# Will this change to a Trainium2 kernel pass its check?

The kernel runs 3 model parts in a row (pe, gru, lumina) on the 8 cores of one Trainium2 chip. It is written with Tile and Bass and kept as a source tree under src/, which a build step joins into one file. The check builds it, runs it in the instruction-level simulator with the race detector on, and compares the outputs with a reference. The source before the change passes.

## The change

~~~diff
--- a/src/common/banks.py
+++ b/src/common/banks.py
@@ -44,8 +44,8 @@
     ("early", (7,), "l_att", "l_att", ("l_row", "warm_att")),
     ("part", (0, 1, 2, 6), "l_wo", "l_wo", ()),
     ("sum", (7, 0), "l_wo", "l_wo", ("part",)),
-    ("rows1_early", (2,), "l_wo", "l_wo", ("part",)),
-    ("l_norm", (3, 4), "l_wo", "l_wo", ()),
+    ("rows1_early", (3,), "l_wo", "l_wo", ()),
+    ("l_norm", (3, 4), "l_wo", "l_wo", ("rows1_early",)),
     ("down_late", (5,), "l_wo", "l_wo", ()),
     ("shift2", (6,), "l_wo", "l_wo", ("part",)),
     ("warm_wo2", (6,), "l_wo", "l_wo", ("part", "shift2")),
--- a/src/lumina/attention.py
+++ b/src/lumina/attention.py
@@ -6,7 +6,6 @@
     nc, sb = k.nc, k.sb
     maxima, rows, probs, done = {}, {}, {}, {}
     turns[2].hold(k.pe)
-    k.pe.after(k.act, v)
     for h in range(HEADS):
         ps = sb.bank(BANKS_MAX[h])
         for t in range(TILES):
@@ -24,6 +23,7 @@
             inst = nc.tensor.matmul(ps[:, t * TOKENS : (t + 1) * TOKENS], lhsT=sb.l_ka[:, h, t * P : (t + 1) * P], rhs=sb.l_qa[:, h], start=True, stop=True)
         k.act.after(k.pe, k.pe.mark(inst))
         probs[h] = k.act.mark(nc.scalar.activation(out=sb.l_PT[:, h].rearrange("p t n -> p (t n)"), in_=ps, func=ACT.Exp, scale=SCALE))
+    k.pe.after(k.act, v)
     row(0)
     row(1)
     score(0)
--- a/src/lumina/enter.py
+++ b/src/lumina/enter.py
@@ -43,7 +43,7 @@
     return angles.spread(k, [(sb.l_angn[:, i], out[:, :].rearrange("p (c s b) -> p s c b", s=2, b=16)) for i, out in enumerate((sb.l_cosT, sb.l_sinT))])
 def blank_rows(k):
     k.pool.after(k.pool, k.pool.n)
-    k.pool.mark(k.nc.gpsimd.memset(k.sb.l_mix[64:128, 1], 0.0))
+    return k.pool.mark(k.nc.gpsimd.memset(k.sb.l_mix[64:128, 1], 0.0))
 def blank(k):
     nc, sb = k.nc, k.sb
     k.pool.after(k.pe, k.down_done)
--- a/src/lumina/layer.py
+++ b/src/lumina/layer.py
@@ -23,6 +23,7 @@
     mixed = attention.run(k, turns, v, early.seed, early.make, spare)
     early.keep()
     output.partials(k, mixed)
+    return mixed
 def middle(k, x, idle, fill):
     return output.finish(k, x, idle, fill)
 
--- a/src/lumina/plan.py
+++ b/src/lumina/plan.py
@@ -67,12 +67,4 @@
     ("l_y", V0 + 29696, (P, 12, 32), BF, "l_down", "end"),
     ("l_yn", V0 + 30464, (32, 1536), BF, "l_down", "end"),
 )
-AFTER_TRUNK = ("l_recv", "l_h2all", "l_rsall", "l_u", "l_bgu", "l_PT", "l_lnr", "l_rl", "l_m2", "l_send", "l_x2", "l_x2b", "l_c", "l_sq2", "l_rstd", "l_h2", "l_hid", "l_sg", "l_y", "l_yn", "g_yT")
-def trunk_use(rows):
-    return [row[0] for row in rows if row[0] not in AFTER_TRUNK]
-HEADS_USE = ("k_mats", "k_minus", "v_cols", "pe_x2", "pe_y0", "g_hT", "g_w_o", "g_b_o", "g_yT", "l_qa", "l_ka", "l_va", "l_m2", "l_PT", "l_lnr", "l_rl", "l_mix", "l_w_o", "l_send", "l_recv")
-END_USE = (
-    "k_mats", "k_eps", "v_cols", "w_dn_last", "pe_hid", "pe_x2", "pe_y0", "pe_y0n", "g_yT", "g_y1", "l_mod", "l_g2", "l_recv", "l_x2", "l_xT", "l_x2b", "l_c",
-    "l_sq2", "l_rstd", "l_h2", "l_h2all", "l_rsall", "l_w_gate", "l_w_up", "l_w_down", "l_sh2", "l_bgu", "l_u", "l_sg", "l_hid", "l_send", "l_y", "l_yn",
-)
 
--- a/src/schedule.py
+++ b/src/schedule.py
@@ -5,7 +5,7 @@
 from src.common.warm import warm
 from src.gru import layer as gru
 from src.gru.output import rows as rows_of
-from src.lumina import enter, fold, plan, project
+from src.lumina import enter, fold, project
 from src.lumina import layer as lumina
 from src.lumina import mlp as mlp_of_lumina
 from src.pe import layer as pe
@@ -17,7 +17,7 @@
     sb = k.sb
     y0, y0_last, y1 = Rows(k, "y0", 10, 768), Rows(k, "y0_last", 10, 256), Rows(k, "y1", 6, 768)
     y2 = [Rows(k, "y2a", 2, 768), Rows(k, "y2b", 2, 768)]
-    with passage(k, "trunk", plan.trunk_use(sb.rows), (), (y0, y1)):
+    with passage(k, "all", [row[0] for row in sb.rows], (y0, y1), (y0_last, *y2)):
         y, entry, angles = pe.run(k)
         angles.spread(k)
         ones, folded, y0_rows = enter.blank(k), fold.Fold(k), mlp.RowsOf(k, y, banks.of("rows0"))
@@ -37,29 +37,26 @@
         seventh.some(20)
         k.pe.after(k.act, narrow)
         project.seed(k, folded, (1,))
-        enter.blank_rows(k)
+        blanked = enter.blank_rows(k)
         k.x.arrived(k.pool, "nall")
         wide_rows, narrow_rows = (0, sb.pe_y0n[:, 0, 0:768], (k.act, wide)), (8, sb.pe_y0n[0:32, 1, 0:768], (k.act, narrow))
         k.x.to_first([y0.pieces(k, wide_rows, narrow_rows), y1.pieces(k, (4, sb.g_y1[0:32, 1], (k.act, last)))])
-        for out in (y0, y1):
-            out.sent(k)
         turns, v = project.run(k, folded, angles.mark, ones, seventh.some)
-    early = gru.Early(k, g)
-    with passage(k, "heads", plan.HEADS_USE):
-        lumina.weigh_heads(k, turns, v, early, lambda: mlp.output_chunk(k, y, 7, seventh.ps, seventh.mark))
-    shifted = []
-    sixth = mlp.LateChunk(k, 6, banks.of("down_late"), [(k.dve, k.dve.n)])
-    def send_early():
-        free = (k.act, k.act.n), (k.dve, k.dve.n)
-        mark = early.rows()
-        shifted.append(mlp_of_lumina.shift_columns(k, free))
-        sixth.some(16)
-        k.x.arrived(k.pool, "att1")
-        k.x.to_first([y1.pieces(k, (0, sb.g_y1[0:64, 0], mark))])
-    def send_rows(part, rows, *ready):
-        k.x.to_first([y2[part].pieces(k, (0, rows, *ready))])
-        y2[part].sent(k)
-    with passage(k, "end", plan.END_USE, (y0, y1), (y0_last, *y2)):
+        early, shifted = gru.Early(k, g), []
+        k.pe.after(k.pool, blanked)
+        mixed = lumina.weigh_heads(k, turns, v, early, lambda: mlp.output_chunk(k, y, 7, seventh.ps, seventh.mark))
+        sixth = mlp.LateChunk(k, 6, banks.of("down_late"), [(k.dve, mixed[2])])
+        def send_early():
+            free = (k.act, k.act.n), (k.dve, k.dve.n)
+            mark = early.rows()
+            sixth.some(16)
+            shifted.append(mlp_of_lumina.shift_columns(k, free))
+            k.pe.after(*mark)
+            k.x.arrived(k.pool, "att1")
+            k.x.to_first([y1.pieces(k, (0, sb.g_y1[0:64, 0], mark))])
+        def send_rows(part, rows, *ready):
+            k.x.to_first([y2[part].pieces(k, (0, rows, *ready))])
+            y2[part].sent(k)
         x2 = lumina.middle(k, x, send_early, sixth.some)
         mlp.output_chunk(k, y, 6, sixth.ps, sixth.mark)
         wide, narrow = mlp.late_rows(k, y, banks.of("rows0_late"))
~~~

## Review

The diff merges the trunk, heads and end passages in src/schedule.py into one, adds a PE wait on blanked between project.run and weigh_heads, and moves the PE wait on v inside src/lumina/attention.py. This look reads src/schedule.py to learn in which order the calls before and after the hunk run, and what the old passages enclosed.

~~~text
$ cat -n src/schedule.py | sed -n '1,80p'
1	from concourse import mybir
2	from src.common import banks, tables
3	from src.common.results import Rows
4	from src.common.sections import passage
5	from src.common.warm import warm
6	from src.gru import layer as gru
7	from src.gru.output import rows as rows_of
8	from src.lumina import enter, fold, plan, project
9	from src.lumina import layer as lumina
10	from src.lumina import mlp as mlp_of_lumina
11	from src.pe import layer as pe
12	from src.pe import mlp
13	def run(k):
14	    with k.tc.manual_schedule(engines={mybir.EngineType.SP}):
15	        stages(k)
16	def stages(k):
17	    sb = k.sb
18	    y0, y0_last, y1 = Rows(k, "y0", 10, 768), Rows(k, "y0_last", 10, 256), Rows(k, "y1", 6, 768)
19	    y2 = [Rows(k, "y2a", 2, 768), Rows(k, "y2b", 2, 768)]
20	    with passage(k, "trunk", plan.trunk_use(sb.rows), (), (y0, y1)):
21	        y, entry, angles = pe.run(k)
22	        angles.spread(k)
23	        ones, folded, y0_rows = enter.blank(k), fold.Fold(k), mlp.RowsOf(k, y, banks.of("rows0"))
24	        weights = lumina.Late(k)
25	        g, late = gru.run(k, entry, weights.beside, folded, angles.make)
26	        x, free = enter.norm_and_send(k, g, late, lambda: y0_rows.turn(range(3)))
27	        weights.behind()
28	        folded.scale()
29	        folded.weights()
30	        last = rows_of(k, sb.l_xT[:, 0:6], (k.dve, x), banks.of("rows1_late"), sb.g_y1[:, 1], k.act)
31	        y0_rows.turn(range(3, 6))
32	        wide, narrow = y0_rows.copy(slice(0, 768))
33	        for line, mark in free:
34	            k.pe.after(line, mark)
35	        project.seed(k, folded, (0,))
36	        seventh = mlp.LateChunk(k, 7, banks.of("down_last"), [(k.act, last)])
37	        seventh.some(20)
38	        k.pe.after(k.act, narrow)
39	        project.seed(k, folded, (1,))
40	        enter.blank_rows(k)
41	        k.x.arrived(k.pool, "nall")
42	        wide_rows, narrow_rows = (0, sb.pe_y0n[:, 0, 0:768], (k.act, wide)), (8, sb.pe_y0n[0:32, 1, 0:768], (k.act, narrow))
43	        k.x.to_first([y0.pieces(k, wide_rows, narrow_rows), y1.pieces(k, (4, sb.g_y1[0:32, 1], (k.act, last)))])
44	        for out in (y0, y1):
45	            out.sent(k)
46	        turns, v = project.run(k, folded, angles.mark, ones, seventh.some)
47	    early = gru.Early(k, g)
48	    with passage(k, "heads", plan.HEADS_USE):
49	        lumina.weigh_heads(k, turns, v, early, lambda: mlp.output_chunk(k, y, 7, seventh.ps, seventh.mark))
50	    shifted = []
51	    sixth = mlp.LateChunk(k, 6, banks.of("down_late"), [(k.dve, k.dve.n)])
52	    def send_early():
53	        free = (k.act, k.act.n), (k.dve, k.dve.n)
54	        mark = early.rows()
55	        shifted.append(mlp_of_lumina.shift_columns(k, free))
56	        sixth.some(16)
57	        k.x.arrived(k.pool, "att1")
58	        k.x.to_first([y1.pieces(k, (0, sb.g_y1[0:64, 0], mark))])
59	    def send_rows(part, rows, *ready):
60	        k.x.to_first([y2[part].pieces(k, (0, rows, *ready))])
61	        y2[part].sent(k)
62	    with passage(k, "end", plan.END_USE, (y0, y1), (y0_last, *y2)):
63	        x2 = lumina.middle(k, x, send_early, sixth.some)
64	        mlp.output_chunk(k, y, 6, sixth.ps, sixth.mark)
65	        wide, narrow = mlp.late_rows(k, y, banks.of("rows0_late"))
66	        warm(k, banks.of("warm_wo2"), 5)
67	        tables.use(k, tables.SILU)
68	        k.x.arrived(k.pool, "h2b")
69	        y0_last.spread(k, (0, sb.pe_y0n[:, 0, 768:1024], (k.act, wide)), (8, sb.pe_y0n[0:32, 1, 768:1024], (k.act, narrow)))
70	        for out in (y0, y1):
71	            out.arrived(k, k.sp)
72	        k.x.arrived(k.sp, "h2b")
73	        mlp_of_lumina.run(k, x2, shifted[0], (k.act, narrow), send_rows)
74	        y0_last.off(k, k.pool)
75	        k.x.departed(k.pool, k.x.so_far())
76	    y0.store(k, k.outs[0], slice(0, 768), (k.nc.sync,) * 2)
77	    y1.store(k, k.outs[1])
78	    with passage(k, "wide", (), (y0_last,)):
79	        y0_last.arrived(k, k.sp)
80	    y0_last.store(k, k.outs[0], slice(768, 1024))
~~~

The order of calls is now clear: lines 44-45 call sent for y0 and y1, and lines 70-71 call arrived for them, inside separate passages. The look asks where passage, sent, arrived, to_first, after and mark are defined, all named in src/schedule.py.

~~~text
$ grep -rnE 'def (passage|sent|arrived|departed|to_first|pieces|after|mark|hold|free|some|off|blank_rows|weigh_heads|run|rows|seed|make|keep|partials|finish|shift_columns|output_chunk|bank|of)\b' src
src/pe/first.py:67:def run(k, loads):
src/pe/norm.py:16:def rows(k, s, t):
src/pe/output.py:62:    def finish(self):
src/pe/output.py:64:def run(k, s, x_mark, first, part, move):
src/pe/layer.py:28:def run(k):
src/pe/layer.py:58:    def keep(n, bank, mark):
src/pe/mlp.py:51:def output_chunk(k, y, m, ps, mark):
src/pe/mlp.py:80:    def some(self, count=HC):
src/pe/attention.py:43:    def finish():
src/pe/attention.py:61:def hold(k, s, job):
src/pe/attention.py:94:def keep(k, s, j):
src/pe/attention.py:112:def run(k, p, s, after_maxes, ahead, behind):
src/gru/output.py:8:    def seed(self, parts=(0, 1)):
src/gru/output.py:36:def rows(k, x, mark, bank, out, line):
src/gru/layer.py:24:def run(k, entry, start, fold, angles):
src/gru/layer.py:26:    def seed():
src/gru/layer.py:39:    def seed(self, i):
src/gru/layer.py:41:    def make(self):
src/gru/layer.py:43:    def keep(self):
src/gru/layer.py:47:    def rows(self):
src/gru/state.py:45:def keep(k, g, s):
src/gru/steps.py:64:def run(k, g, y_last, calls, fills):
src/schedule.py:13:def run(k):
src/common/norm.py:18:def finish(steps):
src/common/norm.py:47:    def finish(self, out, bias):
src/common/arena.py:31:    def bank(self, first, count=1):
src/common/sections.py:3:def passage(k, name, uses, rows=(), sends=()):
src/common/banks.py:68:def of(name):
src/common/lines.py:7:    def mark(self, inst):
src/common/lines.py:15:    def after(self, line, value):
src/common/stream.py:17:    def pieces(self, key, parts, free=(), most=LANES):
src/common/stream.py:29:    def arrived(self, line, i):
src/common/results.py:8:    def pieces(self, k, *pieces):
src/common/results.py:17:    def sent(self, k):
src/common/results.py:28:    def off(self, k, line):
src/common/results.py:31:    def arrived(self, k, line):
src/common/rope.py:32:    def hold(self, line):
src/common/exchange.py:25:    def to_first(self, sends):
src/common/exchange.py:39:    def arrived(self, line, key):
src/common/exchange.py:44:    def off(self, line, key):
(54 lines in all)
~~~

The grep places passage in src/common/sections.py:3 and the row helpers in src/common/results.py. The look reads all of sections.py to learn what the rows and sends arguments, changed by the diff, do at the edges of a passage.

~~~text
$ cat -n src/common/sections.py | sed -n '1,60p'
1	from contextlib import contextmanager
2	@contextmanager
3	def passage(k, name, uses, rows=(), sends=()):
4	    lines = (k.pe, k.act, k.dve, k.pool) if uses else ()
5	    done = {(r.got, 1): [r.buf[:, :, :]] for r in rows}
6	    if uses:
7	        fin = k.tc.alloc_semaphore(f"fin_{name}")
8	        done[fin, len(lines)] = k.sb.whole(uses)
9	        done |= {(r.out, 1): [r.buf[:, :, :]] for r in sends}
10	    with k.tc.tile_critical(name=name, done=done):
11	        yield
12	        for line in lines:
13	            line.after(line, line.n)
14	            line.e.nop().then_inc(fin, 1)
~~~

The grep of src/ for definitions pointed to src/common/results.py:8-31. This look asks what sent, off and arrived do, since the diff drops the loop that called sent for y0 and y1.

~~~text
$ cat -n src/common/results.py | sed -n '1,60p'
1	from src.common.names import BF, CORES
2	SLOTS = 16
3	class Rows:
4	    def __init__(self, k, name, blocks, width):
5	        self.name, self.keys, self.by_owner = name, [], False
6	        self.buf = k.nc.dram_tensor(f"rows_{name}", [blocks, CORES, SLOTS, width], BF)
7	        self.got, self.out = (k.tc.alloc_semaphore(f"{word}_{name}") for word in ("got", "out"))
8	    def pieces(self, k, *pieces):
9	        key, parts = f"{self.name}_{len(self.keys)}", []
10	        for at, src, *marks in pieces:
11	            for pair in marks:
12	                k.pool.after(*pair)
13	            blocks = self.buf[at : at + src.shape[0] // SLOTS]
14	            parts.append(([blocks[:, rank] for rank in range(CORES)], src))
15	        self.keys.append(key)
16	        return key, parts
17	    def sent(self, k):
18	        k.nc.gpsimd.nop().then_inc(self.out, 1)
19	    def spread(self, k, *pieces):
20	        for i, (at, src, (line, mark)) in enumerate(pieces):
21	            key, n = f"{self.name}_{i}", src.shape[0]
22	            k.pool.after(line, mark)
23	            dst = self.buf[:, :, :, :].rearrange("i c b d -> (i c b) d").rearrange("(c r) d -> c r d", c=CORES)
24	            k.x.send(key, dst[:, at * SLOTS : at * SLOTS + n], src, apart=True, repeat="R p f -> S R p f")
25	            self.keys.append(key)
26	        self.by_owner = True
27	        self.sent(k)
28	    def off(self, k, line):
29	        for key in self.keys:
30	            k.x.off(line, key)
31	    def arrived(self, k, line):
32	        for key in self.keys:
33	            k.x.arrived(line, key)
34	        line.e.clobber_nop([line.e.lower_ap(self.buf[:, :, :, :])])
35	        line.e.nop().then_inc(self.got, 1)
36	    def store(self, k, out, cols=slice(None), queues=()):
37	        rows, queues = self.buf[:, :, :, :].rearrange("i c b d -> (i c b) d"), queues or (k.nc.sync,)
38	        if self.by_owner:
39	            dst, src = out[:, cols].rearrange("(i c b) d -> c b i d", c=CORES, b=SLOTS), rows.rearrange("(c i b) d -> c b i d", c=CORES, b=SLOTS)
40	            parts = [(dst[c], src[c]) for c in range(CORES)]
41	        else:
42	            dst, src = (ap.rearrange("(r b) d -> b r d", b=SLOTS) for ap in (out[:, cols], rows))
43	            each = src.shape[1] // len(queues)
44	            parts = [(dst[:, at : at + each], src[:, at : at + each]) for at in range(0, src.shape[1], each)]
45	        for i, (out_part, part) in enumerate(parts):
46	            queues[i % len(queues)].dma_start(out=out_part, in_=part, cond=k.pid < 1)
~~~

In sections.py, lines 12-14 make PE, ACT, DVE and Pool wait for their own last mark and increment fin, so each old boundary could act as a barrier; results.py:18 increments out only, and line 9 expects it for sends. Hazards opened at the lost boundaries: l_qa, l_ka and l_va writers against PE, reuse of PSUM banks, l_mix blanking, and out counts. What does attention.py wait for?

~~~text
$ cat -n src/lumina/attention.py | sed -n '1,70p'
1	from src.common import banks, softmax
2	from src.common.names import ACT, AXIS, P
3	from src.lumina.config import HEADS, SCALE, TILES, TOKENS
4	BANKS_MAX, BANKS_ROW, BANKS_SCORE, BANKS_OUT = (banks.of(n) for n in ("l_max", "l_row", "l_score", "l_out"))
5	def run(k, turns, v, beside, idle, spare):
6	    nc, sb = k.nc, k.sb
7	    maxima, rows, probs, done = {}, {}, {}, {}
8	    turns[2].hold(k.pe)
9	    k.pe.after(k.act, v)
10	    for h in range(HEADS):
11	        ps = sb.bank(BANKS_MAX[h])
12	        for t in range(TILES):
13	            inst = nc.tensor.matmul(ps[:, t * TOKENS : (t + 1) * TOKENS], lhsT=sb.l_qa[:, h, t * P : (t + 1) * P], rhs=sb.l_ka[:, h], start=True, stop=True)
14	        k.dve.after(k.pe, k.pe.mark(inst))
15	        maxima[h] = k.dve.mark(nc.vector.reduce_max(out=sb.l_m2[:, 2 * h : 2 * h + 2], in_=ps.rearrange("p (t n) -> p t n", t=TILES), axis=AXIS.X))
16	    ring = softmax.Pass(BANKS_ROW)
17	    def row(h):
18	        copier = (k.act, k.act, k.dve)[h]
19	        rows[h] = copier, softmax.max_rows(k, sb.l_m2[:, 2 * h : 2 * h + 2], maxima[h], TILES, ring, sb.l_qa[64:65, h], copier)
20	    def score(h):
21	        ps = sb.bank(BANKS_SCORE[h])
22	        k.pe.after(*rows[h])
23	        for t in range(TILES):
24	            inst = nc.tensor.matmul(ps[:, t * TOKENS : (t + 1) * TOKENS], lhsT=sb.l_ka[:, h, t * P : (t + 1) * P], rhs=sb.l_qa[:, h], start=True, stop=True)
25	        k.act.after(k.pe, k.pe.mark(inst))
26	        probs[h] = k.act.mark(nc.scalar.activation(out=sb.l_PT[:, h].rearrange("p t n -> p (t n)"), in_=ps, func=ACT.Exp, scale=SCALE))
27	    row(0)
28	    row(1)
29	    score(0)
30	    row(2)
31	    spare()
32	    spared = k.dve.n
33	    score(1)
34	    score(2)
35	    for h in range(HEADS):
36	        k.pe.after(k.dve, spared if h == HEADS - 1 else maxima[h])
37	        beside(h)
38	        for t in range(TILES):
39	            done[h] = softmax.value_unit(k, sb.bank(BANKS_OUT[h])[:, 0:TOKENS], sb.l_va[:, t, h], sb.l_PT[:, h, t], probs[h], t == 0, t == TILES - 1)
40	    idle()
41	    mixed = {}
42	    for group in ((0, 1), (2,)):
43	        slot = group[0] // 2
44	        for h in group:
45	            mine, sums = softmax.halves(h == 1)
46	            k.act.after(k.pe, done[h])
47	            inst = softmax.log(k, sb.l_lnr[mine, slot], sb.bank(BANKS_OUT[h])[sums, 0:TOKENS])
48	        k.act.chain(inst)
49	        rows = slice(0, 64 * len(group))
50	        k.dve.after(k.act, k.act.mark(softmax.inverse(k, sb.l_rl[rows, slot], sb.l_lnr[rows, slot])))
51	        for h in group:
52	            mine = softmax.halves(h == 1)[0]
53	            k.dve.after(k.pe, done[h])
54	            mixed[h] = k.dve.mark(nc.vector.tensor_mul(sb.l_mix[mine, h // 2], sb.bank(BANKS_OUT[h])[mine, 0:TOKENS], sb.l_rl[mine, slot]))
55	    return mixed
~~~

The definitions of banks of MAX, scores and rows1_early bear on the bank hunk. This look asks what src/common/banks.py, changed by the diff at lines 44-51, says of each name's banks and which earlier names it is ordered after.

~~~text
$ cat -n src/common/banks.py | sed -n '1,80p'
1	from src.common.stages import STAGES
2	ROWS = (
3	    ("tile", (0, 1), "start", "qkv", ()),
4	    ("q", (2,), "start", "qkv", ()),
5	    ("k", (3,), "start", "qkv", ()),
6	    ("pair", (4, 5), "start", "qkv", ()),
7	    ("v", (6,), "start", "qkv", ()),
8	    ("spare", (7,), "start", "qkv", ()),
9	    ("max", (0, 1, 2), "att", "att", ()),
10	    ("max_first", (1, 2, 3, 4), "att", "att", ("max",)),
11	    ("score", (3, 4, 5), "att", "att", ("max_first",)),
12	    ("out", (6, 7), "att", "att", ()),
13	    ("own", (1, 2), "att", "att", ("max", "max_first")),
14	    ("wo0", (0,), "att", "att", ("max",)),
15	    ("norm0", (1, 2), "att", "att", ("max", "max_first", "own")),
16	    ("wo1", (0,), "wo", "wo", ()),
17	    ("norm1", (1, 2), "wo", "wo", ()),
18	    ("up0", (3, 4, 0, 1), "wo", "up", ("wo1", "norm1")),
19	    ("wo2", (5,), "wo", "wo", ()),
20	    ("norm2", (6, 7), "wo", "wo", ()),
21	    ("up", (2, 5, 6, 7), "up", "up", ()),
22	    ("down", (0, 1, 2, 3), "down", "down", ()),
23	    ("rows0", (4, 7), "gru_out", "gru_out", ()),
24	    ("gate_rx", (0, 1), "gru", "gru", ()),
25	    ("gate_z", (2, 3), "gru", "gru", ()),
26	    ("gate_h", (4,), "gru", "gru", ()),
27	    ("state", (5, 6), "down", "gru", ()),
28	    ("warm_gru", (7,), "gru", "gru", ()),
29	    ("shift", (7, 3), "gru", "gru", ("gate_z", "warm_gru")),
30	    ("angles", (1,), "gru", "gru", ("gate_rx",)),
31	    ("late", (1, 3), "gru", "gru_out", ("gate_rx", "gate_z", "shift", "angles")),
32	    ("norm_x", (0, 2), "gru_out", "l_in", ()),
33	    ("rows1_late", (5,), "gru_out", "l_in", ()),
34	    ("down_last", (5,), "l_in", "l_qkv", ("rows1_late",)),
35	    ("warm_in", (3,), "l_in", "l_in", ()),
36	    ("pack", (0, 1, 2), "l_qkv", "l_qkv", ()),
37	    ("mean", (3, 4), "l_qkv", "l_qkv", ()),
38	    ("l_v", (6, 7), "l_qkv", "l_qkv", ()),
39	    ("l_score", (0, 1, 2), "l_att", "l_att", ()),
40	    ("l_max", (3, 4, 6), "l_att", "l_att", ()),
41	    ("l_out", (3, 4, 5), "l_att", "l_att", ("l_max",)),
42	    ("l_row", (7, 2), "l_att", "l_att", ("l_score",)),
43	    ("warm_att", (7,), "l_att", "l_att", ("l_row",)),
44	    ("early", (7,), "l_att", "l_att", ("l_row", "warm_att")),
45	    ("part", (0, 1, 2, 6), "l_wo", "l_wo", ()),
46	    ("sum", (7, 0), "l_wo", "l_wo", ("part",)),
47	    ("rows1_early", (2,), "l_wo", "l_wo", ("part",)),
48	    ("l_norm", (3, 4), "l_wo", "l_wo", ()),
49	    ("down_late", (5,), "l_wo", "l_wo", ()),
50	    ("shift2", (6,), "l_wo", "l_wo", ("part",)),
51	    ("warm_wo2", (6,), "l_wo", "l_wo", ("part", "shift2")),
52	    ("rows0_late", (7,), "l_wo", "l_wo", ("sum",)),
53	    ("gate", (0, 2, 3, 5), "l_ff", "l_ff", ()),
54	    ("gated", (1, 6, 4, 7), "l_ff", "l_ff", ()),
55	    ("part2", (0, 1, 2, 6), "l_down", "l_down", ()),
56	    ("sum2", (3, 4), "l_down", "l_down", ()),
57	    ("rows2", (5, 7, 0, 1), "l_down", "l_down", ("part2",)),
58	)
59	def checked(rows):
60	    stage, table = STAGES.index, {}
61	    for i, (name, banks, first, last, _) in enumerate(rows):
62	        for other, others, a, b, _ in rows[:i]:
63	            meet = stage(first) <= stage(b) and stage(a) <= stage(last) and set(banks) & set(others)
64	            assert not meet or other in rows[i][4], (other, name)
65	        table[name] = banks
66	    return table
67	TABLE = checked(ROWS)
68	def of(name):
69	    banks = TABLE[name]
70	    return banks[0] if len(banks) == 1 else banks
~~~

The diff makes weigh_heads return mixed and uses mixed[2] as the wait of the sixth chunk. This look asks in src/lumina/output.py what partials waits for and writes, and which banks and tiles finish touches after it.

~~~text
$ cat -n src/lumina/output.py | sed -n '1,80p'
1	from src.common import banks, consts, norm
2	from src.common.names import P
3	from src.common.warm import warm
4	from src.lumina import mod, reduce
5	from src.lumina.config import EPS, GATE_A, KC, OWN, PARTS, TOKENS, WIDTH
6	BANKS, BANKS_SUM, BANKS_NORM, BANK_SPARE = (banks.of(n) for n in ("part", "sum", "l_norm", "warm_wo2"))
7	def partials(k, mixed):
8	    nc, sb = k.nc, k.sb
9	    spreads, banks_of = [], lambda m: sb.bank(BANKS[m % 4])[:, 0:TOKENS]
10	    for i in range(2):
11	        k.stream.wait(k.pe, f"l_w_o{i}")
12	    def product(m, chunk):
13	        if m >= 4 and chunk == 0:
14	            k.pe.after(*spreads[m - 4])
15	        for h in ((0, 1), (2,))[chunk]:
16	            k.pe.after(k.dve, mixed[h])
17	        w = sb.l_w_o[:, chunk, m * P : (m + 1) * P]
18	        return nc.tensor.matmul(banks_of(m), lhsT=w, rhs=sb.l_mix[:, chunk], start=chunk == 0, stop=chunk == 1)
19	    for m in range(4):
20	        product(m, 0)
21	    for m in range(KC):
22	        if m >= 4:
23	            product(m, 0)
24	        mark = k.pe.mark(product(m, 1))
25	        spreads.append(reduce.spread(k, m, banks_of(m), mark))
26	        reduce.send(k, "att", spreads, "nall")
27	def finish(k, x_mark, idle, fill):
28	    nc, sb = k.nc, k.sb
29	    idle()
30	    parts = []
31	    k.dve.after(k.dve, x_mark)
32	    for part, chunks in enumerate(PARTS):
33	        x2 = sb.l_x2[:, chunks]
34	        reduce.gated(k, "att", part, BANKS_SUM[part], GATE_A, x2)
35	        rounded = k.dve.mark(nc.vector.tensor_add(sb.l_x2b[:, chunks], x2, sb.l_xT[:, chunks]))
36	        x2_mark = k.dve.mark(nc.vector.tensor_add(x2, x2, sb.l_xT[:, chunks]))
37	        parts += [(sb.l_x2b[:, m], k.dve, rounded) for m in range(chunks.start, chunks.stop)]
38	    total = norm.sums(k, parts, BANKS_NORM[0], OWN)
39	    def gather(part, mark):
40	        chunks = PARTS[part]
41	        k.pool.after(k.dve, mark)
42	        k.x.gather(f"h2{'ab'[part]}", sb.l_h2all[:, :, chunks].rearrange("p r c t -> p r (c t)"), sb.l_h2[:, chunks].rearrange("p c t -> p (c t)"), (k.pool, "att1"))
43	    steps = norm.split_norm(
44	        k, x2_mark, sb.l_x2[:, :, :], total, sb.l_c[:, :, :], sb.l_sq2[:, :, :], sb.l_rstd[:, 1], sb.l_rstd[:, 0], KC, OWN, WIDTH,
45	        consts.eps(k, EPS), BANKS_NORM, sb.l_h2[:, :, :], sb.l_g2[:, :], PARTS, gather,
46	    )
47	    next(steps)
48	    warm(k, BANK_SPARE, 3)
49	    k.pool.after(k.act, norm.finish(steps))
50	    k.x.gather("root", sb.l_rsall[:, :, :], sb.l_rstd[:, 0])
51	    fill()
52	    return x2_mark
~~~

attention.py:10-14 writes the l_max banks before the moved wait on v, and banks.py:38 and 40 both list bank 6, for l_v and l_max. src/schedule.py:46 shows v comes from project.run. Which engine copies l_v, l_qa and l_ka, and do the v copies come before turns[2]?

~~~text
$ cat -n src/lumina/project.py | sed -n '1,80p'
1	from src.common import banks, consts, norm, rope, vectors
2	from src.common.names import ACT, ALU, P
3	from src.lumina.config import EPS, TOKENS, XC
4	BANKS, BANKS_MEAN, BANKS_V = banks.of("pack"), banks.of("mean"), banks.of("l_v")
5	def packs(k):
6	    sb, low, high = k.sb, slice(0, 64), slice(64, 128)
7	    return (
8	        ("lumina_gq", [(low, sb.l_qa[0:64, 0], k.act), (high, sb.l_qa[0:64, 1], k.act)]),
9	        ("lumina_gqk", [(low, sb.l_qa[0:64, 2], k.act), (high, sb.l_ka[0:64, 0], k.act)]),
10	        ("lumina_gk", [(low, sb.l_ka[0:64, 1], k.act), (high, sb.l_ka[0:64, 2], k.dve)]),
11	    )
12	def seed(k, fold, tiles):
13	    for i in range(3) if 0 in tiles else ():
14	        fold.seed(k.sb.bank(BANKS[i])[:, 0:TOKENS], i * P, P, True)
15	    for t in tiles:
16	        fold.seed(k.sb.bank(BANKS_V[t])[:, 0:192], 384, 192, False)
17	def product(k, i, fold):
18	    nc, sb = k.nc, k.sb
19	    ps = sb.bank(BANKS[i])[:, 0:TOKENS]
20	    for c in range(XC):
21	        k.pe.after(k.dve, fold.folded[0, c])
22	        inst = nc.tensor.matmul(ps, lhsT=sb.l_w_qkv[:, c, i * P : (i + 1) * P], rhs=sb.l_nall[:, :, c], start=False, stop=(c == XC - 1), skip_group_check=True)
23	    raw = k.pe.mark(inst)
24	    k.act.after(k.pe, raw)
25	    return raw, k.act.mark(nc.scalar.activation(out=sb.l_sq[:, i], in_=ps, func=ACT.Square))
26	def head_norm(k, i, raw, square, gain):
27	    nc, sb = k.nc, k.sb
28	    ms = sb.bank(BANKS_MEAN[i % 2])[:, 0:TOKENS]
29	    k.pe.after(k.act, square)
30	    mean = k.pe.mark(nc.tensor.matmul(ms, lhsT=sb.k_head[:, :], rhs=sb.l_sq[:, i], start=True, stop=True))
31	    m = norm.root(k, BANKS_MEAN[i % 2], TOKENS, mean, 1, consts.eps(k, EPS), sb.l_ln[:, i], sb.l_rs[:, i])
32	    k.dve.after(k.pe, raw)
33	    k.dve.after(k.act, m)
34	    return k.dve.mark(nc.vector.scalar_tensor_tensor(out=sb.l_qg[:, i], in0=sb.bank(BANKS[i])[:, 0:TOKENS], scalar=vectors.col(k, gain), in1=sb.l_rs[:, i], op0=ALU.mult, op1=ALU.mult))
35	def values(k, fold, t):
36	    nc, sb = k.nc, k.sb
37	    ps = sb.bank(BANKS_V[t])[:, 0:192]
38	    for c in range(XC):
39	        k.pe.after(k.dve, fold.folded[1, c])
40	        for i in range(4):
41	            rows = ps[32 * i : 32 * i + 32]
42	            inst = nc.tensor.matmul(rows, lhsT=sb.l_nall[:, 4 * t + i, c], rhs=sb.l_w_qkv[:, c, 384:576], start=False, stop=(c == XC - 1), skip_group_check=True)
43	    return k.pe.mark(inst)
44	def keep_values(k, t, mark):
45	    nc, sb = k.nc, k.sb
46	    ps = sb.bank(BANKS_V[t])[:, 0:192]
47	    k.act.after(k.pe, mark)
48	    for head in range(3):
49	        at = 64 * (head % 2)
50	        inst = nc.scalar.copy(sb.l_va[:, t, head, at : at + 64], ps[:, 64 * head : 64 * head + 64])
51	    return k.act.mark(inst)
52	def turn(k, i, mark):
53	    return rope.add(k, mark, BANKS[i], TOKENS, k.sb.l_t1[:, i], k.sb.l_t2[:, i], packs(k)[i][1])
54	def angled(k, i, normed):
55	    sb = k.sb
56	    return rope.products(k, sb.l_qg[:, i], (k.dve, normed), sb.l_cosT[:, :], sb.l_sinT[:, :], sb.l_t1[:, i], sb.l_t2[:, i], None)
57	def run(k, fold, tables, ones, fill):
58	    gains = [gain for gain, _ in packs(k)]
59	    k.dve.after(k.act, tables)
60	    k.act.after(k.pool, ones)
61	    k.x.arrived(k.pe, "nall")
62	    raws, squares, marks, turns = {}, {}, {}, {}
63	    for i in range(2):
64	        raws[i], squares[i] = product(k, i, fold)
65	    marks[0] = angled(k, 0, head_norm(k, 0, raws[0], squares[0], gains[0]))
66	    raws[2], squares[2] = product(k, 2, fold)
67	    marks[1] = angled(k, 1, head_norm(k, 1, raws[1], squares[1], gains[1]))
68	    v0 = values(k, fold, 0)
69	    marks[2] = angled(k, 2, head_norm(k, 2, raws[2], squares[2], gains[2]))
70	    v1 = values(k, fold, 1)
71	    turns[0] = turn(k, 0, marks[0])
72	    turns[1] = turn(k, 1, marks[1])
73	    keep_values(k, 0, v0)
74	    fill(6)
75	    turns[2] = turn(k, 2, marks[2])
76	    fill(6)
77	    return turns, keep_values(k, 1, v1)
~~~

output.py shows PE in partials waits for mixed, so banks 3, 4 and 5 are released there. src/lumina/plan.py, cut by the diff, places tiles with stage spans. The look asks which l_att and l_wo tiles share bytes with tiles of earlier stages, since the edges of passages are gone.

~~~text
$ cat -n src/lumina/plan.py | sed -n '1,80p'
1	from src.common.names import BF, F32, P
2	from src.pe.plan import A0, W_DN
3	W0 = 68608
4	V0 = 4096
5	L0, L1 = A0, A0 + 29184 + 18048
6	ROWS = (
7	    ("l_w_qkv", W0, (P, 12, 576), BF, "down", "l_qkv"),
8	    ("l_w_o", W0 + 13824, (P, 2, 1536), BF, "down", "l_wo"),
9	    ("l_w_mod", W_DN, (P, 12, 1152), BF, "start", "qkv"),
10	    ("l_w_gate", W0 + 47616, (P, 12, 512), BF, "gru", "l_ff"),
11	    ("l_w_up", W0 + 59904, (P, 12, 512), BF, "gru", "l_ff"),
12	    ("l_w_down", W0 + 72192, (P, 4, 1536), BF, "gru", "l_down"),
13	    ("l_silu", 3264, (P, 12), BF, "start", "wo"),
14	    ("l_modown", 3296, (P, 9), F32, "start", "gru"),
15	    ("l_mod", 3360, (P, 8, 9), F32, "start", "end"),
16	    ("l_g1", 3648, (P, 12), F32, "start", "end"),
17	    ("l_g2", 3712, (P, 12), F32, "start", "end"),
18	    ("l_th", 3776, (P, 12), F32, "start", "gru"),
19	    ("l_c0", 3872, (P, 12), F32, "start", "gru"),
20	    ("l_nT", L0 + 25856, (P, 6, 32), BF, "l_in", "l_in"),
21	    ("l_cx", L0 + 26240, (P, 6, 32), F32, "l_in", "l_in"),
22	    ("l_sqx", L0 + 27008, (P, 6, 32), BF, "l_in", "l_in"),
23	    ("l_rx", L0 + 27392, (P, 2, 32), F32, "l_in", "l_in"),
24	    ("l_nall", L0 + 7680, (P, 8, 6, 32), BF, "up", "l_qkv"),
25	    ("l_sh", 3936, (P, 12), BF, "start", "end"),
26	    ("l_brow", W0 + 22272, (P, 576), BF, "gru", "l_qkv"),
27	    ("l_f0", L0 + 5120, (P, 576), F32, "gru", "l_in"),
28	    ("l_f1", L0 + 10752, (P, 576), F32, "gru", "l_in"),
29	    ("l_f2", L0 + 13056, (P, 576), F32, "gru", "l_in"),
30	    ("l_f3", L0 + 15360, (P, 576), F32, "gru", "l_in"),
31	    ("l_f4", L0 + 52480, (P, 576), F32, "gru", "l_in"),
32	    ("l_f5", W0 + 19968, (P, 576), F32, "gru", "l_in"),
33	    ("l_xT", L1, (P, 12, 32), BF, "l_in", "l_wo"),
34	    ("l_angx", W0 + 84480, (P, 8, 2, 32, 2), BF, "gru", "l_in"),
35	    ("l_angn", L0 + 7424, (P, 2, 2, 32), BF, "up", "l_in"),
36	    ("l_cosT", W0 + 86784, (P, 256), BF, "gru", "l_qkv"),
37	    ("l_sinT", W0 + 87296, (P, 256), BF, "gru", "l_qkv"),
38	    ("l_recv", V0, (P, 8, 384), BF, "l_in", "l_down"),
39	    ("l_h2all", V0 + 6144, (P, 8, 12, 32), BF, "l_in", "l_ff"),
40	    ("l_sq", V0 + 18432, (P, 3, 256), BF, "l_qkv", "l_qkv"),
41	    ("l_rs", V0 + 19968, (P, 3, 256), F32, "l_qkv", "l_qkv"),
42	    ("l_ln", V0 + 23040, (P, 3, 256), F32, "l_qkv", "l_qkv"),
43	    ("l_qg", V0 + 26112, (P, 3, 256), BF, "l_qkv", "l_qkv"),
44	    ("l_t1", V0 + 27648, (P, 3, 256), BF, "l_qkv", "l_qkv"),
45	    ("l_t2", V0 + 29184, (P, 3, 256), BF, "l_qkv", "l_qkv"),
46	    ("l_qa", W_DN + 19456, (P, 3, 256), BF, "gru", "l_att"),
47	    ("l_ka", W_DN + 20992, (P, 3, 256), BF, "gru", "l_att"),
48	    ("l_va", W_DN + 22528, (P, 2, 3, 128), BF, "gru", "l_att"),
49	    ("l_PT", V0 + 35328, (P, 3, 2, 256), BF, "l_att", "l_att"),
50	    ("l_lnr", V0 + 38400, (P, 2, 256), F32, "l_att", "l_att"),
51	    ("l_rl", V0 + 40448, (P, 2, 256), F32, "l_att", "l_att"),
52	    ("l_m2", V0 + 42496, (P, 6), BF, "l_att", "l_att"),
53	    ("l_mix", V0 + 42528, (P, 2, 256), BF, "l_in", "l_wo"),
54	    ("l_send", V0 + 43552, (P, 8, 12, 32), BF, "l_wo", "l_down"),
55	    ("l_x2", V0 + 18432, (P, 12, 32), F32, "l_wo", "l_down"),
56	    ("l_x2b", V0 + 19968, (P, 12, 32), BF, "l_wo", "l_wo"),
57	    ("l_c", V0 + 20736, (P, 12, 32), F32, "l_wo", "l_wo"),
58	    ("l_sq2", V0 + 22272, (P, 12, 32), BF, "l_wo", "l_wo"),
59	    ("l_rstd", V0 + 23040, (P, 2, 32), F32, "l_wo", "l_wo"),
60	    ("l_rsall", V0 + 33536, (P, 8, 32), F32, "l_in", "l_ff"),
61	    ("l_u", V0 + 19968, (P, 2, 256), F32, "l_ff", "l_ff"),
62	    ("l_sh2", 1312, (P, 12), BF, "start", "end"),
63	    ("l_bgu", 1280, (P, 8), F32, "start", "end"),
64	    ("l_h2", V0 + 23296, (P, 12, 32), BF, "l_wo", "l_wo"),
65	    ("l_hid", V0 + 24064, (P, 4, 256), BF, "l_ff", "l_down"),
66	    ("l_sg", V0 + 26112, (P, 2, 256), F32, "l_ff", "l_ff"),
67	    ("l_y", V0 + 29696, (P, 12, 32), BF, "l_down", "end"),
68	    ("l_yn", V0 + 30464, (32, 1536), BF, "l_down", "end"),
69	)
70	AFTER_TRUNK = ("l_recv", "l_h2all", "l_rsall", "l_u", "l_bgu", "l_PT", "l_lnr", "l_rl", "l_m2", "l_send", "l_x2", "l_x2b", "l_c", "l_sq2", "l_rstd", "l_h2", "l_hid", "l_sg", "l_y", "l_yn", "g_yT")
71	def trunk_use(rows):
72	    return [row[0] for row in rows if row[0] not in AFTER_TRUNK]
73	HEADS_USE = ("k_mats", "k_minus", "v_cols", "pe_x2", "pe_y0", "g_hT", "g_w_o", "g_b_o", "g_yT", "l_qa", "l_ka", "l_va", "l_m2", "l_PT", "l_lnr", "l_rl", "l_mix", "l_w_o", "l_send", "l_recv")
74	END_USE = (
75	    "k_mats", "k_eps", "v_cols", "w_dn_last", "pe_hid", "pe_x2", "pe_y0", "pe_y0n", "g_yT", "g_y1", "l_mod", "l_g2", "l_recv", "l_x2", "l_xT", "l_x2b", "l_c",
76	    "l_sq2", "l_rstd", "l_h2", "l_h2all", "l_rsall", "l_w_gate", "l_w_up", "l_w_down", "l_sh2", "l_bgu", "l_u", "l_sg", "l_hid", "l_send", "l_y", "l_yn",
77	)
~~~

project.py:73-77 shows ACT copies V bank 6 before turns[2] and bank 7 after it; plan.py gives stage spans, with l_x2 and later tiles over l_sq to l_t2. The earlier definitions list points to src/gru/layer.py:39-47. Which marks and banks do Early.seed, make, keep and rows use, given that rows1_early moves to bank 3?

~~~text
$ cat -n src/gru/layer.py | sed -n '1,60p'
1	from src.common import banks, tables
2	from src.common.lines import Batch
3	from src.common.warm import warm
4	from src.gru import load, output, state, steps
5	def prefetch(k, between):
6	    up, first = k.up_done, load.input_weights(k)
7	    between = [(key, [(out, in_)]) for key, out, in_ in between]
8	    for items, mark in ((first[:3], k.wo_done), (first[3:], up[0]), (load.recurrent_weights(k), up[3]), (between, up[7]), (load.output_weights(k), up[7])):
9	        for key, parts in items:
10	            k.stream.pieces(key, parts, [(k.pe, mark), (k.pool, k.x2_moved), (k.dve, k.x2_read)])
11	def small_loads(k, free):
12	    batch = Batch(k.tc, "gru_small")
13	    for line, mark in free:
14	        k.pool.after(line, mark)
15	    load.small(k, batch)
16	    return batch
17	class Entry:
18	    def __init__(self, k, small):
19	        self.k, self.g, self.small, self.blank = k, steps.Steps(), small, state.blank(k)
20	    def chunk(self, c, mark):
21	        if c == 0:
22	            state.first(self.k, self.g, self.small, self.blank)
23	        self.last = mark
24	def run(k, entry, start, fold, angles):
25	    g, late = entry.g, output.Output(k, 2, 1, banks.of("late"))
26	    def seed():
27	        k.pe.after(k.act, fold.rows)
28	        warm(k, banks.of("warm_gru"), 2)
29	        late.seed()
30	    def beside(parts):
31	        return lambda: [part() for part in parts]
32	    fills = {3: (fold.scale, fold.scale), 4: (fold.scale, fold.scale), 5: (fold.scale, fold.keep_shift)}
33	    steps.run(k, g, entry.last, {0: start, 4: beside((angles, fold.shift)), 5: seed}, fills)
34	    tables.use(k, tables.ATTENTION)
35	    return g, late
36	class Early:
37	    def __init__(self, k, g):
38	        self.k, self.g, self.part = k, g, output.Output(k, 0, 2, (banks.of("early"),))
39	    def seed(self, i):
40	        self.part.seed((i,))
41	    def make(self):
42	        self.made = self.part.add(self.g, 0)
43	    def keep(self):
44	        k = self.k
45	        k.act.after(k.pe, self.made)
46	        self.kept = k.act.mark(k.nc.scalar.copy(k.sb.g_yT[:, :, :], self.part.banks[0]))
47	    def rows(self):
48	        k = self.k
49	        return k.act, output.rows(k, k.sb.g_yT[:, :, :], (k.act, self.kept), banks.of("rows1_early"), k.sb.g_y1[:, 0], k.act)
~~~

output.py:25-34 hands partial sums to reduce.spread, send and gated, and schedule.py passes free to shift_columns. This look asks where in src/lumina PE or another engine waits before reusing a bank, to close banks 0, 6 and 7.

~~~text
$ grep -rnE '(pe|line|pool)\.after\(|def (spread|send|gated|shift_columns|blank)|for .*free|ready|BANK.* = |BANKS_SHIFT|shift2|l_send|l_recv' src/lumina
src/lumina/reduce.py:6:def spread(k, m, ps, mark):
src/lumina/reduce.py:7:    dst, src = k.sb.l_send[:, :, m], ps.rearrange("p (s t) -> p s t", t=OWN)
src/lumina/reduce.py:9:    line.after(k.pe, mark)
src/lumina/reduce.py:12:def send(k, key, spreads, behind):
src/lumina/reduce.py:16:                k.pool.after(line, mark)
src/lumina/reduce.py:17:            dst = k.sb.l_recv[:, :, :].rearrange("p r (m t) -> p r m t", t=OWN)[:, :, chunks].rearrange("p r m t -> p r (m t)")
src/lumina/reduce.py:18:            k.x.scatter(f"{key}{i}", dst, k.sb.l_send[:, :, chunks].rearrange("p s m t -> p s (m t)"), (k.pool, behind))
src/lumina/reduce.py:24:        inst = k.nc.tensor.matmul(ps, lhsT=k.sb.k_ident[:, :], rhs=k.sb.l_recv[:, r, cols], start=(r == 0), stop=(r == 7))
src/lumina/reduce.py:26:def gated(k, key, part, bank, which, out):
src/lumina/output.py:6:BANKS, BANKS_SUM, BANKS_NORM, BANK_SPARE = (banks.of(n) for n in ("part", "sum", "l_norm", "warm_wo2"))
src/lumina/output.py:14:            k.pe.after(*spreads[m - 4])
src/lumina/output.py:16:            k.pe.after(k.dve, mixed[h])
src/lumina/output.py:41:        k.pool.after(k.dve, mark)
src/lumina/output.py:49:    k.pool.after(k.act, norm.finish(steps))
src/lumina/layer.py:18:    def spread(self, k):
src/lumina/mlp.py:5:BANKS_GATE, BANKS_UP, BANKS_DOWN, BANKS_SUM, BANKS_ROWS, BANK_SHIFT = (banks.of(n) for n in ("gate", "gated", "part2", "sum2", "rows2", "shift2"))
src/lumina/mlp.py:7:def shift_columns(k, free):
src/lumina/mlp.py:9:    for pair in (*free, (k.dve, k.gains)):
src/lumina/mlp.py:10:        k.pe.after(*pair)
src/lumina/mlp.py:35:            k.pe.after(*past)
src/lumina/mlp.py:58:        k.pe.after(k.dve, hid[j])
src/lumina/mlp.py:67:            k.pe.after(*spreads[m - 4])
src/lumina/mlp.py:74:        k.pe.after(*spread)
src/lumina/mlp.py:86:            k.pe.after(k.dve, k.dve.mark(nc.vector.scalar_tensor_tensor(out=y, in0=sums[:, m - chunks.start], scalar=gate, in1=sb.l_x2[:, m], op0=ALU.mult, op1=ALU.add)))
src/lumina/mlp.py:88:        line.after(k.pe, k.pe.mark(inst))
src/lumina/project.py:4:BANKS, BANKS_MEAN, BANKS_V = banks.of("pack"), banks.of("mean"), banks.of("l_v")
src/lumina/project.py:21:        k.pe.after(k.dve, fold.folded[0, c])
src/lumina/project.py:29:    k.pe.after(k.act, square)
src/lumina/project.py:39:        k.pe.after(k.dve, fold.folded[1, c])
src/lumina/plan.py:38:    ("l_recv", V0, (P, 8, 384), BF, "l_in", "l_down"),
src/lumina/plan.py:54:    ("l_send", V0 + 43552, (P, 8, 12, 32), BF, "l_wo", "l_down"),
src/lumina/plan.py:70:AFTER_TRUNK = ("l_recv", "l_h2all", "l_rsall", "l_u", "l_bgu", "l_PT", "l_lnr", "l_rl", "l_m2", "l_send", "l_x2", "l_x2b", "l_c", "l_sq2", "l_rstd", "l_h2", "l_hid", "l_sg", "l_y", "l_yn", "g_yT")
src/lumina/plan.py:73:HEADS_USE = ("k_mats", "k_minus", "v_cols", "pe_x2", "pe_y0", "g_hT", "g_w_o", "g_b_o", "g_yT", "l_qa", "l_ka", "l_va", "l_m2", "l_PT", "l_lnr", "l_rl", "l_mix", "l_w_o", "l_send", "l_recv")
src/lumina/plan.py:75:    "k_mats", "k_eps", "v_cols", "w_dn_last", "pe_hid", "pe_x2", "pe_y0", "pe_y0n", "g_yT", "g_y1", "l_mod", "l_g2", "l_recv", "l_x2", "l_xT", "l_x2b", "l_c",
src/lumina/plan.py:76:    "l_sq2", "l_rstd", "l_h2", "l_h2all", "l_rsall", "l_w_gate", "l_w_up", "l_w_down", "l_sh2", "l_bgu", "l_u", "l_sg", "l_hid", "l_send", "l_y", "l_yn",
src/lumina/mod.py:12:    k.pool.after(*cols)
src/lumina/mod.py:13:    k.pool.after(k.act, k.act.mark(nc.scalar.activation(out=sb.l_th[:, :], in_=cond, func=ACT.Tanh, scale=0.5)))
src/lumina/mod.py:19:    k.pe.after(k.pool, silu)
src/lumina/mod.py:32:def send(k, read, past):
src/lumina/mod.py:34:        k.pool.after(line, m)
(63 lines in all)
~~~

attention.py:8 holds PE on turns[2], and schedule.py:36 and 51 give LateChunk a list of marks. This look asks in src/common/rope.py, pointed to by the definitions list at line 32, which marks hold waits for, because bank 6 depends on an ACT mark.

~~~text
$ grep -rnE . src/common/rope.py
1:from src.common.names import P
2:class Tables:
3:    def __init__(self, wide, bank):
4:        self.wide, self.bank, self.turned, self.copied = wide, bank, 0, 0
5:    def spread(self, k, jobs, parts=range(4)):
6:        nc, copies = k.nc, [(i, h) for i in range(len(jobs)) for h in range(2)]
7:        k.pool.after(k.pe, self.turned)
8:        for i, h in (copies[part] for part in parts):
9:            angles = jobs[i][0]
10:            n = angles.shape[1]
11:            src = angles.unsqueeze(3).broadcast_to([P, n, 32, 2])
12:            spread = k.pool.mark(nc.gpsimd.tensor_copy(self.wide[:, 4 * i : 4 * i + n, h], src))
13:        return lambda: self.turn(k, jobs, spread)
14:    def turn(self, k, jobs, spread):
15:        nc, sb = k.nc, k.sb
16:        k.pe.after(k.pool, spread)
17:        k.pe.after(k.act, self.copied)
18:        ps = sb.bank_bf(self.bank)
19:        for i, (angles, _) in enumerate(jobs):
20:            for t in range(angles.shape[1]):
21:                src = self.wide[:, 4 * i + t].rearrange("p h i two -> p (h i two)")
22:                inst = nc.tensor.transpose(ps[:, (4 * i + t) * P : (4 * i + t + 1) * P], src, sb.k_ident[:, :])
23:        self.turned = k.pe.mark(inst)
24:        k.act.after(k.pe, self.turned)
25:        for i, (angles, out) in enumerate(jobs):
26:            cols = ps[:, 4 * i * P : (4 * i + angles.shape[1]) * P]
27:            self.copied = k.act.mark(nc.scalar.copy(out, cols.rearrange("p (t c b) -> p t c b", c=8, b=16)))
28:        return self.copied
29:class Turn:
30:    def __init__(self, raw, turned, read):
31:        self.raw, self.turned, self.read = raw, turned, read
32:    def hold(self, line):
33:        for pair in self.read:
34:            line.after(*pair)
35:def products(k, raw, raw_mark, cos, sin, t1, t2, free):
36:    k.dve.after(*raw_mark)
37:    k.dve.after(k.pe, free)
38:    k.nc.vector.tensor_mul(t1, raw, cos)
39:    return k.dve.mark(k.nc.vector.tensor_mul(t2, raw, sin))
40:def add(k, mark, bank, n, t1, t2, outs):
(50 lines in all)
~~~

The list shows hold waits for each pair in read, but not how add fills read, past line 40. shift_columns waits for free at mlp.py:9-10. Bank 6 in l_max stays partly open, but likely closes. The check now has to show: does every lost boundary wait have a replacement?

## Verdict

1. The change joins trunk, heads and end into one passage. The old edges made PE, ACT, DVE and Pool finish and increment fin (sections.py:12-14). It also moves the wait on v and puts rows1_early in bank 3.
2. l_mix blanking: Pool clears rows 64:128 of slot 1 (enter.py, in the hunk), PE reads them at output.py:18. PE now waits for blanked. DVE writes other rows at attention.py:54.
3. Bank 6: l_v is copied by ACT at project.py:73, before turn 2 at line 75. PE holds on turns[2] (attention.py:8), which likely includes an ACT mark; the end of rope.py was not read. Bank 7 is copied last, and the moved wait on v precedes row(0).
4. Banks 3, 4, 5: PE waits for mixed at output.py:15-16; DVE waited for ACT's inverse (attention.py:50). sixth waits for mixed[2]. PE waits for the rows1_early copy before l_norm reuses bank 3.
5. Banks 0, 6, 7 after partials: PE waits for free, the ACT and DVE counts taken after partials (mlp.py:9-10).
6. out of y0 and y1 loses increment and expectation together; got stays (results.py:32-35).
7. Open: l_qa and l_ka blanks, ordered likely through ones (project.py:60), and earlier tenants of the l_att and l_wo bytes, ordered likely through the PE, ACT and DVE marks. The heaviest risk is step 3, and it likely closes.

Forecast: passes.

## The check

~~~text
tile_stack_pe_gru_lumina.py: 47 modules, 2422 lines
Relative error of output 0 in the simulator: 2.944e-03
Relative error of output 1 in the simulator: 4.072e-03
Relative error of output 2 in the simulator: 4.547e-03
1 passed
~~~

## What the pass rests on

The check passed. PE reads the cleared rows of l_mix at output.py:18, and the hunk of src/schedule.py adds a PE wait on blanked. Who else writes or reads l_mix, and which waits on Pool marks exist in src/ that could order the clearing without it?

~~~text
$ grep -rnE 'after\(k\.pool|l_mix|blanked|\(k\.pool, |blank_rows' src
src/pe/first.py:11:    k.pool.after(k.pool, k.pool.n)
src/pe/first.py:61:        self.p.silu = mod.condition(k, (k.pool, k.cols))
src/pe/first.py:153:        k.pe.after(k.pool, k.cols)
src/pe/norm.py:24:    k.dve.after(k.pool, s.roots[t])
src/pe/output.py:21:            k.dve.after(k.pool, k.cols)
src/pe/layer.py:42:        k.sp.after(k.pool, k.pool.mark(nc.gpsimd.memset(sb.pe_xo[:, 1], 0.0)))
src/pe/mlp.py:61:    k.dve.after(k.pool, k.x2_moved)
src/pe/attention.py:109:    k.pe.after(k.pool, p.blank)
src/gru/layer.py:10:            k.stream.pieces(key, parts, [(k.pe, mark), (k.pool, k.x2_moved), (k.dve, k.x2_read)])
src/gru/state.py:28:    k.act.after(k.pool, blank)
src/gru/state.py:29:    k.dve.after(k.pool, blank)
src/schedule.py:40:        blanked = enter.blank_rows(k)
src/schedule.py:41:        k.x.arrived(k.pool, "nall")
src/schedule.py:46:        k.pe.after(k.pool, blanked)
src/schedule.py:55:            k.x.arrived(k.pool, "att1")
src/schedule.py:65:        k.x.arrived(k.pool, "h2b")
src/schedule.py:72:        k.x.departed(k.pool, k.x.so_far())
src/common/norm.py:49:        k.dve.after(k.pool, self.gained)
src/common/rope.py:16:        k.pe.after(k.pool, spread)
src/lumina/reduce.py:18:            k.x.scatter(f"{key}{i}", dst, k.sb.l_send[:, :, chunks].rearrange("p s m t -> p s (m t)"), (k.pool, behind))
src/lumina/output.py:18:        return nc.tensor.matmul(banks_of(m), lhsT=w, rhs=sb.l_mix[:, chunk], start=chunk == 0, stop=chunk == 1)
src/lumina/output.py:42:        k.x.gather(f"h2{'ab'[part]}", sb.l_h2all[:, :, chunks].rearrange("p r c t -> p r (c t)"), sb.l_h2[:, chunks].rearrange("p c t -> p (c t)"), (k.pool, "att1"))
src/lumina/project.py:60:    k.act.after(k.pool, ones)
src/lumina/plan.py:53:    ("l_mix", V0 + 42528, (P, 2, 256), BF, "l_in", "l_wo"),
src/lumina/mod.py:19:    k.pe.after(k.pool, silu)
src/lumina/enter.py:29:    k.pool.after(k.pool, k.pool.n)
src/lumina/enter.py:32:    k.x.gather("nall", sb.l_nall[:, :, :, :].rearrange("p r c t -> p r (c t)"), sb.l_nT[:, :, :].rearrange("p c t -> p (c t)"), (k.pool, "mod"), apart=True)
src/lumina/enter.py:44:def blank_rows(k):
src/lumina/enter.py:45:    k.pool.after(k.pool, k.pool.n)
src/lumina/enter.py:46:    return k.pool.mark(k.nc.gpsimd.memset(k.sb.l_mix[64:128, 1], 0.0))
src/lumina/enter.py:50:    k.pool.after(k.pool, k.pool.n)
src/lumina/attention.py:54:            mixed[h] = k.dve.mark(nc.vector.tensor_mul(sb.l_mix[mine, h // 2], sb.bank(BANKS_OUT[h])[mine, 0:TOKENS], sb.l_rl[mine, slot]))
~~~

The grep over src/ shows one clearing at enter.py:46, one DVE writer at attention.py:54 and one reader at output.py:18. Waits on Pool marks by PE are listed at schedule.py:46 and in earlier stages (pe/first.py:153, pe/attention.py:109, mod.py:19, rope.py:16). With line 46 gone, does the check find the clearing and the PE read unordered?

Pool clears l_mix[64:128, 1] at enter.py:46, and PE reads all rows of that slot at output.py:18. The waits on mixed cover the rows written by DVE, not the Pool clearing. The old edge of the trunk passage made the order through fin; in the changed kernel the PE wait on blanked at schedule.py:46 replaces it. Without it no mark read so far orders the clearing before the product, so the race detector should report a data race on l_mix between Pool and PE.

~~~diff
--- a/src/schedule.py
+++ b/src/schedule.py
@@ -43,7 +43,6 @@
         k.x.to_first([y0.pieces(k, wide_rows, narrow_rows), y1.pieces(k, (4, sb.g_y1[0:32, 1], (k.act, last)))])
         turns, v = project.run(k, folded, angles.mark, ones, seventh.some)
         early, shifted = gru.Early(k, g), []
-        k.pe.after(k.pool, blanked)
         mixed = lumina.weigh_heads(k, turns, v, early, lambda: mlp.output_chunk(k, y, 7, seventh.ps, seventh.mark))
         sixth = mlp.LateChunk(k, 6, banks.of("down_late"), [(k.dve, mixed[2])])
         def send_early():
~~~

Data race: the race detector should raise RaceCondition for l_mix, between the memset on Pool at enter.py:46 and the matmul on PE at output.py:18.

~~~text
tile_stack_pe_gru_lumina.py: 47 modules, 2421 lines
E   concourse.bass_interp.WorkerRaceCondition: Worker process crashed during simulation: 1 (exit code 1), 2 (exit code 1), 3 (exit code 1), 4 (exit code 1), 5 (exit code 1), 6 (exit code 1), 7 (exit code 1), 8 (exit code 1)
E   Worker 1 raised bass_rust.RaceCondition: Single-core race (core 0)
E   READ(timed_kernel/l_mix_221) without proper synchronization with prior op WRITE(timed_kernel/l_mix_221) which is Pool instruction #84, but this READ is only synchronized with Pool instructions through #82.
E   Prior Instruction I-4219 :  PL Memset wait:S[line_pool]>=61 out=[dt.bfloat16@timed_kernel/l_mix_221_set+33024:[[512, 64], [1, 256]]] mode=Const constant=0  update:S[line_pool]++1 layer=timed_kernel
E   Current Instruction I-5253 :  PE Matmult wait:S[line_dve]>=212 out=[dt.float32@psum_banks_set:[[4096, 128], [1, 256]]] in=[dt.bfloat16@timed_kernel/l_mix_221_set+256:[[512, 128], [1, 256]], dt.bfloat16@timed_kernel/l_w_o_176_set+1536:[[3072, 128], [1, 128]]] start_tensor_calc=False stop_tensor_calc=True tile_size=(128, 128) tile_position=(0, 0)  update:S[line_pe]++1 layer=timed_kernel
E   Prior WRITE AP: PhysicalAccessPattern(ap=[[512, 64], [1, 256]], offset=33024, dtype=dt.bfloat16, dynamic_ap_info=None, memref='timed_kernel/l_mix_221', memsetref='timed_kernel/l_mix_221_set', shape_register=None, bass_ap=None)
E   Current READ AP: PhysicalAccessPattern(ap=[[512, 128], [1, 256]], offset=256, dtype=dt.bfloat16, dynamic_ap_info=None, memref='timed_kernel/l_mix_221', memsetref='timed_kernel/l_mix_221_set', shape_register=None, bass_ap=None)
E   Shadow view of prior WRITE:2162
E   Shadow view of current READ:2433
E   Prior Instruction Traceback:
E     File "test_sim_stack_pe_gru_lumina.py", line 1161, in test_tile_stack_pe_gru_lumina
E       _rtest()
E     File "test_sim_stack_pe_gru_lumina.py", line 867, in test_tile_stack_pe_gru_lumina
E       _ret = tile_stack_pe_gru_lumina_kernel(tc, ins, outs)
E     File "src/main.py:35, in tile_stack_pe_gru_lumina_kernel
E       schedule__run(k)
E     File "src/schedule.py:15, in schedule__run
E       schedule__stages(k)
E     File "src/schedule.py:40, in schedule__stages
E       blanked = lumina_enter__blank_rows(k)
E     File "src/lumina/enter.py:46, in lumina_enter__blank_rows
E       return k.pool.mark(k.nc.gpsimd.memset(k.sb.l_mix[64:128, 1], 0.0))
E   Current Instruction Traceback:
E     File "test_sim_stack_pe_gru_lumina.py", line 1161, in test_tile_stack_pe_gru_lumina
E       _rtest()
E     File "test_sim_stack_pe_gru_lumina.py", line 867, in test_tile_stack_pe_gru_lumina
E       _ret = tile_stack_pe_gru_lumina_kernel(tc, ins, outs)
E     File "src/main.py:35, in tile_stack_pe_gru_lumina_kernel
E       schedule__run(k)
E     File "src/schedule.py:15, in schedule__run
E       schedule__stages(k)
E     File "src/schedule.py:46, in schedule__stages
E       mixed = lumina_layer__weigh_heads(k, turns, v, early, lambda: pe_mlp__output_chunk(k, y, 7, seventh.ps, seventh.mark))
E     File "src/lumina/layer.py:25, in lumina_layer__weigh_heads
E       lumina_output__partials(k, mixed)
E     File "src/lumina/output.py:24, in lumina_output__partials
E       mark = k.pe.mark(product(m, 1))
E     File "src/lumina/output.py:18, in product
E       return nc.tensor.matmul(banks_of(m), lhsT=w, rhs=sb.l_mix[:, chunk], start=chunk == 0, stop=chunk == 1)
E   caused by RuntimeError: in instruction I-5253: OpDebugInfo(OpDebugInfoData { op_name: None, tensorizer_id: None, filename: Some("tile_stack_pe_gru_lumina.py"), lineno: Some(1214), bass_funcname: Some("lumina_output__partials.<locals>.product"), kernel_name: Some("test_tile_stack_pe_gru_lumina:timed_kernel"), 
E   (The other workers' errors are in this exception's `raised`, and on stderr.)
1 failed
~~~

## Why

The changed kernel passed. Pool clears l_mix[64:128, 1] at src/lumina/enter.py:46, and PE reads that slot at src/lumina/output.py:18. With the edge of the trunk passage gone, the PE wait on blanked in src/schedule.py orders the two. The run without that line bears it out: worker 1 raised RaceCondition on l_mix, with the memset as Pool instruction #84 and the read synchronized with Pool only through #82. No run isolates the moved wait on v, the new bank of rows1_early or the wait of sixth on mixed[2].

To carry away: in these runs the PE read of l_mix held with a passage edge after the Pool clearing, or with the PE wait on blanked, and raced with neither.

Read before the verdict: src/schedule.py:1-80, src/common/sections.py:1-60, src/common/results.py:1-60, src/lumina/attention.py:1-70, src/common/banks.py:1-80, src/lumina/output.py:1-80, src/lumina/project.py:1-80, src/lumina/plan.py:1-80, src/gru/layer.py:1-60.
